# Will this change to a Trainium2 kernel pass its check?

The kernel runs 3 model parts in a row (pythia, phi, minicpm) on the 8 cores of one Trainium2 chip. It is written with Tile and Bass and kept as a source tree under src/, which a build step joins into one file. The check builds it, runs it in the instruction-level simulator with the race detector on, and compares the outputs with a reference. The source before the change passes.

## The change

~~~diff
--- a/src/common/buffers.py
+++ b/src/common/buffers.py
@@ -15,6 +15,6 @@
         self.mixT = self.place("mixT", [P, len(MIX), cfg.tokens])
     def open_hidden(self):
         self.hid = self.place("hid", [P, HIDDEN, self.cfg.tokens])
-    def wide(self, name, t):
-        return self.place(name, [P, WIDTH], at=t * WIDTH * 2)
+    def wide(self, name, i):
+        return self.place(name, [P, WIDTH], at=i * WIDTH * 2)
 
--- a/src/common/down.py
+++ b/src/common/down.py
@@ -1,13 +1,14 @@
 from src.common.dense import COLS, HIDDEN, MIX
 from src.common.evac import Evac
 from src.common.kit import P, WIDTH
-def down(kit, cfg, d, buf, weights, part):
+def down(kit, cfg, parts, buf, weights, order=range(WIDTH // COLS)):
     nc, evac = kit.nc, Evac(kit)
-    cols = cfg.columns(d)
     steps = [(buf.hid, j, j, P) for j in range(HIDDEN)] + [(buf.mixT, m, HIDDEN + m, n) for m, (_, n) in enumerate(MIX)]
-    for c in range(WIDTH // COLS):
-        bank = kit.arena.bank("mm", [P, COLS])
-        for i, (src, row, w, n) in enumerate(steps):
-            nc.tensor.matmul(bank[:], lhsT=src[:n, row, cols], rhs=weights[c][:n, w, :], start=i == 0, stop=i == len(steps) - 1)
-        evac.copy(part[:, c * COLS : (c + 1) * COLS], bank[:])
+    for c in order:
+        for d, part in parts.items():
+            bank = kit.arena.bank("mm", [P, COLS])
+            for i, (src, row, w, n) in enumerate(steps):
+                lhsT = src[:n, row, cfg.columns(d)]
+                nc.tensor.matmul(bank[:], lhsT=lhsT, rhs=weights[c][:n, w, :], start=i == 0, stop=i == len(steps) - 1)
+            evac.copy(part[:, c * COLS : (c + 1) * COLS], bank[:])
 
--- a/src/common/emit.py
+++ b/src/common/emit.py
@@ -1,7 +1,8 @@
+from src.common.exchange import LATE
 from src.common.kit import BF16, CORES, OWN, P, QUARTER
 def emit_rows(kit, y, landing, out):
     every = kit.arena.place(landing, [P, CORES, QUARTER], BF16)
-    kit.wire.gather(every[:], y)
+    kit.wire.gather(every[:], y, stream=LATE)
     rows = out.rearrange("(r t a) (q f) -> q t a r f", t=2, a=OWN, q=4)
     for q in range(4):
         for t in range(2):
--- a/src/common/exchange.py
+++ b/src/common/exchange.py
@@ -1,21 +1,18 @@
 from src.common.kit import CORES
 GROUP = [list(range(CORES))]
+LATE = "late"
 class Wire:
     def __init__(self, kit):
         self.kit = kit
-    def _cast(self, pairs, **pattern):
+    def _cast(self, pairs, stream=None, **pattern):
         tc, dsts = self.kit.tc, [d for d, _ in pairs]
-        with tc.collective(replica_groups=GROUP, shared_outs=dsts, sems=1) as cc:
+        with tc.collective(replica_groups=GROUP, shared_outs=dsts, sems=1, stream=stream) as cc:
             total = sum(cc.remote_dma_broadcast_einops(d, s, remote_sem=cc.sems[0], **pattern) for d, s in pairs)
             cc.wait_inc(cc.sems[0], total, acquire=dsts)
-    def scatter_tokens(self, dst, src):
-        self._cast([(dst, src)], rearrange="R (S a) c -> S (R a) c")
+    def scatter_tokens(self, dst, src, stream=None):
+        self._cast([(dst, src)], stream, rearrange="R (S a) c -> S (R a) c")
     def scatter(self, dst, src):
         self._cast([(dst, src)], rearrange="R p S f -> S p R f")
-    def gather_tokens(self, dst, src):
-        n = src.shape[1] // 2
-        pairs = [(dst[:, i : i + n], src[:, i : i + n]) for i in (0, n)]
-        self._cast(pairs, repeat="R p x m -> S p x R m")
-    def gather(self, dst, src):
-        self._cast([(dst, src)], repeat="R p f -> S p R f")
+    def gather(self, dst, src, stream=None):
+        self._cast([(dst, src)], stream, repeat="R p f -> S p R f")
 
--- a/src/common/layout.py
+++ b/src/common/layout.py
@@ -1,59 +1,88 @@
-RING = 93_952
 BANK_BYTES = 2048
-_A = RING
+_A, _B, _C, _D, _E = 0, 66_560, 117_760, 138_240, 158_720
+ARENA_BYTES = 196_096
+_UP = 10_240
+_DOWN = 13_312
 SBUF = {
-    "p_h_att": _A,
-    "p_h_mlp": _A + 20_480,
-    "p_x": _A + 40_960,
-    "p_qk": _A + 61_440,
-    "p_v": _A + 66_560,
-    "p_qkT": _A + 40_960,
-    "p_prob": _A + 49_152,
-    "p_probT": _A + 55_296,
-    "p_hid": _A + 69_120,
-    "p_mixT": _A + 79_360,
-    "p_part": _A,
-    "p_recv": _A + 20_480,
-    "p_resid0": _A + 61_440,
-    "p_resid1": _A + 64_000,
-    "p_y0": _A + 66_560,
-    "p_y1": _A + 67_840,
-    "p_bout": _A + 51_200,
-    "p_out0": _A + 51_200,
-    "p_out1": _A + 10_240,
-    "f_h": _A + 40_960,
-    "f_qk": _A,
-    "f_v": _A + 2_560,
-    "f_qkT": _A + 3_840,
-    "f_prob": _A + 20_480,
-    "f_probT": _A + 23_552,
-    "f_hid": _A + 69_120,
-    "f_mixT": _A + 79_360,
-    "f_part": _A + 51_200,
-    "f_recv": _A + 40_960,
-    "f_scaled": _A + 36_864,
-    "f_bout": _A + 36_864,
-    "f_resid": _A + 61_440,
-    "f_y": _A + 64_000,
-    "f_out": _A + 51_200,
+    "p_h_att": _A + 38_400,
+    "p_h_mlp": _C,
+    "p_x": _D,
+    "p_qk": _A + 58_880,
+    "p_v": _A + 64_000,
+    "p_qkT": _D,
+    "p_prob": _D + 8_192,
+    "p_probT": _D + 14_336,
+    "p_hid": _E,
+    "p_mixT": _E + 10_240,
+    "p_part": _E + 13_312,
+    "p_recv": _E + 23_552,
+    "p_resid0": _D + 10_240,
+    "p_resid1": _D + 12_800,
+    "p_bout": _D + 15_360,
+    "p_y0": _D + 17_920,
+    "p_y1": _D + 19_200,
+    "p_out0": _B + 51_200 - 10_240,
+    "p_out1": _B + 51_200 - 10_240,
+    "f_h_land": _C + 10_240,
+    "f_h": _D,
+    "f_scaled": _C + 10_240,
+    "f_qk": _E,
+    "f_v": _E + 2_560,
+    "f_qkT": _E + 3_840,
+    "f_prob": _C + 10_240,
+    "f_probT": _C + 13_312,
+    "f_hid": _E + 13_312,
+    "f_mixT": _E + 10_240,
+    "f_part": _E + 23_552,
+    "f_recv": _E,
+    "f_resid": _D + 10_240,
+    "f_bout": _D + 15_360,
+    "f_y": _D + 19_200,
+    "f_out": _E + 23_552,
     "m_latT": _A,
-    "m_shares": _A,
+    "m_shares": _B + 40_960,
+    **{f"p_wqkv{i}": _A + i * 9_600 for i in range(4)},
+    **{f"p_wup{i}": _B + i * _UP for i in range(5)},
+    **{f"p_wdown{i}": _A + i * _DOWN for i in range(5)},
+    **{f"f_wqkv{i}": _B + i * 9_600 for i in range(4)},
+    "f_wup0": _B + 38_400,
+    "f_wup1": _C,
+    **{f"f_wup{i + 2}": _A + i * _DOWN for i in range(3)},
+    **{f"f_wdown{i}": _A + (3 + i) * _DOWN for i in range(2)},
+    **{f"f_wdown{i + 2}": _B + i * _DOWN for i in range(3)},
+    "m_w_q": _C + 10_240,
+    "m_w_uk": _C + 29_440,
+    "m_lat0": _B + 39_936,
+    "m_rot0": _B + 48_128,
+    "m_w_kv": _B + 49_664,
+    **{f"m_lat{i + 1}": _B + i * _DOWN for i in range(3)},
+    **{f"m_rot{i + 1}": _B + i * _DOWN + 8_192 for i in range(3)},
+    "m_w_uv": _A + 3 * _DOWN,
+    "m_w_o": _A + 3 * _DOWN + 10_240,
+    "m_w_gate": _C,
+    "m_w_up": _A,
+    "m_w_down": _B,
 }
-def _stack(at, **sizes):
+def _stack(spans, **sizes):
+    spans = list(spans)
+    at, end = spans.pop(0)
     for name, size in sizes.items():
+        size = (size + 31) // 32 * 32
+        while at + size > end:
+            at, end = spans.pop(0)
         SBUF[f"m_{name}"] = at
-        at += (size + 31) // 32 * 32
-    return at
-ARENA_BYTES = _stack(
-    _A + 82_432,
-    x_send=1280, x_recv=1280, x_sum=320, mine=320, every=2560, rms_square=320, rms_scaled=320,
-    q_rows=320, q_send=960, q_every=960, q_rot=1280, rot_part=640, rot_out=320, key_out=32,
-    down=32, key=32, fresh=32, fresh_rows=2048, prob0=1280, prob1=1280, ctxT=640, mix=160, ukT=2560,
+        at += size
+_stack(
+    [(_E + 33_792, ARENA_BYTES), (_E + 18_432, _E + 23_552), (_E + 11_776, _E + 13_312), (_D + 12_800, _D + 15_360)],
+    x_recv=1280, x_sum=320, mine=320, q_rows=320, rot_part=640, rot_out=320, key_out=32, down=32, key=32, fresh=32,
+    every=2560, ukT=2560, ctxT=640, mix=160, fresh_rows=2048,
 )
+SBUF |= {"m_x_send": SBUF["m_fresh_rows"], "m_rms_square": SBUF["m_rot_part"], "m_rms_scaled": SBUF["m_rot_part"] + 320}
+SBUF |= {"m_q_every": SBUF["m_x_recv"], "m_q_rot": _D + 16_640, "m_q_send": _D + 15_360, "m_prob0": _C + 10_240 + 19_200, "m_prob1": _B + 38_400}
 _stack(
-    _A + 10_240,
-    mix_every=1280, att=320, att_every=2560, middle=1280, late_square=2560, late_scaled=2560, h=1280,
-    gate=1024, hid=512, share=1280, y=1280,
+    [(_A + 32_000, _A + 39_936), (_A + 62_976, _B), (_E + 20_992, _E + 23_552), (_D + 12_800, _D + 15_360)],
+    mix_every=1280, att=320, att_every=2560, middle=1280, h=1280, gate=1024,
+    late_square=2560, hid=512, late_scaled=2560, share=1280, y=1280,
 )
 BANKS = {
     "mm": (0, 1, 2, 3),
--- a/src/common/stream.py
+++ b/src/common/stream.py
@@ -1,19 +1,9 @@
 from src.common.kit import BF16
-from src.common.layout import RING
 class Stream:
     def __init__(self, kit):
-        self.kit, self.pos = kit, 0
-    def tile(self, name, shape):
-        size = 2
-        for n in shape[1:]:
-            size *= n
-        size = (size + 31) // 32 * 32
-        if self.pos + size > RING:
-            self.pos = 0
-        at, self.pos = self.pos, self.pos + size
-        return self.kit.arena.place(name, shape, BF16, at=at)
+        self.kit = kit
     def load(self, name, shape, parts):
-        tile = self.tile(name, shape)
+        tile = self.kit.arena.place(name, shape, BF16)
         for view, src in parts:
             self.kit.nc.sync.dma_start(out=view(tile), in_=src)
         return tile
--- a/src/minicpm/plan.py
+++ b/src/minicpm/plan.py
@@ -19,8 +19,9 @@
         self.w_uv = self.kit.stream.load("m_w_uv", [P, LAT_CHUNKS, WIDTH], [(lambda t: t[:], src)])
     def out(self):
         self.w_o = self._rows("w_o", OWN_COLS)
+    def gate(self):
+        self.w_gate = self._rows("w_gate", OWN_HIDDEN)
     def mlp(self):
-        self.w_gate = self._rows("w_gate", OWN_HIDDEN)
         self.w_up = self._rows("w_up", OWN_HIDDEN)
         src = self.kit.ins["minicpm_w_down"].rearrange("(i p) n -> p i n", p=HID_TILE)
         self.w_down = self.kit.stream.load("m_w_down", [P, HID_TILES, WIDTH], [(lambda t: t[:HID_TILE], src)])
--- a/src/phi/enter.py
+++ b/src/phi/enter.py
@@ -1,13 +1,20 @@
-from src.common.kit import BF16, CHUNKS, CORES, P
+from src.common.kit import BF16, CHUNKS, CORES, P, QUARTER
 from src.common.spread import BLOCKS, normalize_owned, turn_owned
 from src.phi.config import CFG
 class Input:
     def __init__(self, kit, y, small):
         rows = normalize_owned(kit, y, CFG.eps)
         mine = turn_owned(kit, rows, small.g_a, small.b_a)
+        land = kit.arena.place("f_h_land", [P, CORES, QUARTER], BF16)
+        kit.wire.gather(land[:], mine[:])
         self.every = kit.arena.place("f_h", [P, CHUNKS, CFG.tokens], BF16)
-        tokens = self.every[:].rearrange("p x (r m) -> p x r m", r=CORES)
-        kit.wire.gather_tokens(tokens, mine[:].rearrange("p (x m) -> p x m", x=CHUNKS))
+        self._sort(kit, land)
+    def _sort(self, kit, land):
+        nc = kit.nc
+        src = land[:].rearrange("p r (x m) -> p x r m", x=CHUNKS)
+        dst = self.every[:].rearrange("p x (r m) -> p x r m", r=CORES)
+        for copy, part in ((nc.vector.tensor_copy, slice(0, 10)), (nc.scalar.copy, slice(10, 16)), (nc.gpsimd.tensor_copy, slice(16, 20))):
+            copy(out=dst[:, part], in_=src[:, part])
     def tile(self, t, k):
         return self.all(k)[:, t * P : (t + 1) * P]
     def all(self, k):
--- a/src/phi/finish.py
+++ b/src/phi/finish.py
@@ -1,17 +1,17 @@
 from src.common.down import down
 from src.common.emit import emit_rows
+from src.common.exchange import LATE
 from src.common.fold import fold, residual
 from src.common.kit import BF16, P, QUARTER
 from src.common.loads import load_out_bias
 from src.phi.config import CFG
 def output(kit, buf, weights, x):
     resid = residual(kit, "f_resid", load_out_bias(kit, CFG), x)
-    recv = []
-    for d in range(CFG.tiles):
-        part = buf.wide("part", d)
-        down(kit, CFG, d, buf, weights, part)
-        recv.append(buf.wide("recv", d))
-        kit.wire.scatter_tokens(recv[-1][:], part[:])
+    parts = {d: buf.wide("part", d) for d in range(CFG.tiles)}
+    down(kit, CFG, parts, buf, weights, order=(2, 3, 4, 0, 1))
+    recv = [buf.wide("recv", d) for d in parts]
+    for d, part in parts.items():
+        kit.wire.scatter_tokens(recv[d][:], part[:], stream=LATE)
     y = kit.arena.place("f_y", [P, QUARTER], BF16)
     fold(kit, recv, resid, y)
     return y
--- a/src/pythia/finish.py
+++ b/src/pythia/finish.py
@@ -1,5 +1,6 @@
 from src.common.down import down
 from src.common.emit import emit_rows
+from src.common.exchange import LATE
 from src.common.fold import fold, residual
 from src.common.kit import BF16, P, QUARTER
 from src.common.loads import load_out_bias
@@ -9,12 +10,14 @@
     bias = load_out_bias(kit, CFG)
     return [residual(kit, f"p_resid{half}", bias, own_rows(kit, half)[:]) for half in range(2)]
 def half_output(kit, buf, weights, resid, half):
-    recv = []
-    for d in (2 * half, 2 * half + 1):
-        part = buf.wide("part", d)
-        down(kit, CFG, d, buf, weights, part)
-        recv.append(buf.wide("recv", d))
-        kit.wire.scatter_tokens(recv[-1][:], part[:])
+    parts = {2 * half + u: buf.wide("part", u) for u in range(2)}
+    recv = [buf.wide("recv", u) for u in range(2)]
+    if half:
+        down(kit, CFG, parts, buf, weights)
+    for u, (d, part) in enumerate(parts.items()):
+        if not half:
+            down(kit, CFG, {d: part}, buf, weights)
+        kit.wire.scatter_tokens(recv[u][:], part[:], stream=LATE if half else None)
     y = kit.arena.place(f"p_y{half}", [P, QUARTER], BF16)
     fold(kit, recv, resid[half], y)
     return y
--- a/src/schedule.py
+++ b/src/schedule.py
@@ -39,10 +39,14 @@
     finish.emit_half(kit, y1, 1)
     m = Weights(kit)
     cache = Cache(kit)
-    for b in range(SEQS):
+    m.key_up()
+    m.query()
+    cache.load(0)
+    m.latent()
+    for b in range(1, SEQS):
         cache.load(b)
-    for load in (m.key_up, m.query, m.latent, m.value_up, m.out, m.mlp):
-        load()
+    m.value_up()
+    m.out()
     m_small = MiniSmall(kit, pool)
     send = m_enter.partial_columns(kit, f, f_down, y0)
     x = m_enter.Input(kit, send, m_small)
@@ -55,6 +59,8 @@
     attend = Attend(kit, cache, Fresh(kit, x, m.w_kv, m_small), q)
     for b in range(SEQS):
         attend.sequence(b)
+    m.gate()
+    m.mlp()
     mixed = mix.mix_heads(kit, attend.ctxT, m.w_uv)
     middle = mix.middle(kit, mixed, m.w_o, x.rows())
     hid = m_mlp.gated(kit, middle, m, m_small)
~~~

## Review

The diff moves the loads m.gate and m.mlp behind the attention loop and replaces the ring allocator by fixed offsets. The question for src/schedule.py is in which order the tiles of the three models are placed and used.

~~~text
$ cat -n src/schedule.py | sed -n '1,80p'
1	from src.common.buffers import Buffers
2	from src.common.evac import Evac
3	from src.common.loads import load_down, load_projections, load_up
4	from src.minicpm import enter as m_enter, finish as m_finish, mix, mlp as m_mlp, query
5	from src.minicpm.attend import Attend
6	from src.minicpm.cache import Cache
7	from src.minicpm.config import SEQS
8	from src.minicpm.fresh import Fresh
9	from src.minicpm.plan import Small as MiniSmall, Weights
10	from src.phi import enter, finish as phi_finish, heads as phi_heads, mlp as phi_mlp
11	from src.phi.config import CFG as PHI
12	from src.phi.plan import Small as PhiSmall
13	from src.pythia import finish, heads, mlp, norm
14	from src.pythia.config import CFG as PYTHIA
15	from src.pythia.plan import Small as PythiaSmall
16	def run(kit, pool):
17	    p = Buffers(kit, PYTHIA)
18	    rows = norm.load_rows(kit, p)
19	    p_small = PythiaSmall(kit, pool)
20	    w_qkv = load_projections(kit, PYTHIA)
21	    w_up = load_up(kit, PYTHIA)
22	    norm.both_norms(kit, p, rows, p_small)
23	    heads.projections(kit, p, w_qkv, p_small)
24	    w_down = load_down(kit, PYTHIA)
25	    heads.attend(kit, p)
26	    mlp.hidden_layer(kit, p, w_up, p_small)
27	    resid = finish.residuals(kit)
28	    y0 = finish.half_output(kit, p, w_down, resid, 0)
29	    f, f_small = Buffers(kit, PHI), PhiSmall(kit, pool)
30	    h = enter.Input(kit, y0, f_small)
31	    y1 = finish.half_output(kit, p, w_down, resid, 1)
32	    finish.emit_half(kit, y0, 0)
33	    f_qkv = load_projections(kit, PHI)
34	    f_up = load_up(kit, PHI)
35	    phi_heads.projections(kit, f, h, f_qkv, f_small)
36	    f_down = load_down(kit, PHI)
37	    phi_heads.attend(kit, f)
38	    phi_mlp.hidden_layer(kit, f, h, f_up, f_small)
39	    finish.emit_half(kit, y1, 1)
40	    m = Weights(kit)
41	    cache = Cache(kit)
42	    for b in range(SEQS):
43	        cache.load(b)
44	    for load in (m.key_up, m.query, m.latent, m.value_up, m.out, m.mlp):
45	        load()
46	    m_small = MiniSmall(kit, pool)
47	    send = m_enter.partial_columns(kit, f, f_down, y0)
48	    x = m_enter.Input(kit, send, m_small)
49	    out = phi_finish.output(kit, f, f_down, y0[:])
50	    evac = Evac(kit)
51	    for b in range(SEQS):
52	        cache.turn(b, evac)
53	    ukT = query.turn_key_up(kit, m.w_uk)
54	    q = query.queries(kit, x, m.w_q, ukT, m_small)
55	    attend = Attend(kit, cache, Fresh(kit, x, m.w_kv, m_small), q)
56	    for b in range(SEQS):
57	        attend.sequence(b)
58	    mixed = mix.mix_heads(kit, attend.ctxT, m.w_uv)
59	    middle = mix.middle(kit, mixed, m.w_o, x.rows())
60	    hid = m_mlp.gated(kit, middle, m, m_small)
61	    m_finish.finish(kit, m_mlp.share(kit, hid, m.w_down), middle)
62	    phi_finish.emit(kit, out)
~~~

The order is printed: Pythia, Phi, then the MiniCPM loads at lines 40-45, and Phi output at line 49, after MiniCPM's input at lines 47-48 and before the rest of its body. Following layout.py from the diff, the question is whether each size depends on a shape that src/minicpm/plan.py shows.

~~~text
$ cat -n src/minicpm/plan.py | sed -n '1,60p'
1	from src.common.columns import columns
2	from src.common.kit import ALU, BF16, CHUNKS, F32, P, WIDTH
3	from src.minicpm.config import HID_TILE, HID_TILES, LAT_CHUNKS, LATENT, OWN_COLS, OWN_HEADS, OWN_HIDDEN, ROT, HEAD, NOPE
4	class Weights:
5	    def __init__(self, kit):
6	        self.kit = kit
7	    def _rows(self, name, cols, chunks=CHUNKS):
8	        src = self.kit.ins[f"minicpm_{name}"].rearrange("(k c) n -> c k n", k=chunks)
9	        return self.kit.stream.load(f"m_{name}", [P, chunks, cols], [(lambda t: t[:], src)])
10	    def key_up(self):
11	        src = self.kit.ins["minicpm_w_uk"].rearrange("(k c) h e -> c k (h e)", c=P)
12	        self.w_uk = self.kit.stream.load("m_w_uk", [P, LAT_CHUNKS, OWN_HEADS * NOPE], [(lambda t: t[:], src)])
13	    def query(self):
14	        self.w_q = self._rows("w_q", OWN_HEADS * HEAD)
15	    def latent(self):
16	        self.w_kv = self._rows("w_kv", LATENT + ROT)
17	    def value_up(self):
18	        src = self.kit.ins["minicpm_w_uv"].rearrange("(k c) h e -> c k (h e)", c=P)
19	        self.w_uv = self.kit.stream.load("m_w_uv", [P, LAT_CHUNKS, WIDTH], [(lambda t: t[:], src)])
20	    def out(self):
21	        self.w_o = self._rows("w_o", OWN_COLS)
22	    def mlp(self):
23	        self.w_gate = self._rows("w_gate", OWN_HIDDEN)
24	        self.w_up = self._rows("w_up", OWN_HIDDEN)
25	        src = self.kit.ins["minicpm_w_down"].rearrange("(i p) n -> p i n", p=HID_TILE)
26	        self.w_down = self.kit.stream.load("m_w_down", [P, HID_TILES, WIDTH], [(lambda t: t[:HID_TILE], src)])
27	class Small:
28	    def __init__(self, kit, pool):
29	        nc, ins = kit.nc, kit.ins
30	        vectors = [(n, ins[f"minicpm_{n}"]) for n in ("g_a", "g_m", "g_c")] + [(n, ins[f"phi_{n}"]) for n in ("b_o", "b_down")]
31	        cols = columns(kit, "m_cols", vectors, pool)
32	        self.g_a, self.g_m, self.g_c = (cols[n] for n in ("g_a", "g_m", "g_c"))
33	        self.b_out = pool.tile([P, CHUNKS], F32, name="m_bout", tag="m_bout")
34	        nc.vector.tensor_add(self.b_out[:], cols["b_o"], cols["b_down"])
35	        self.cos, self.sin = self._angles(kit, pool)
36	    def _angles(self, kit, pool):
37	        nc, out = kit.nc, []
38	        for n in ("cos", "sin"):
39	            row = kit.tmp("m_row", [1, 4, 2, ROT // 2], BF16)
40	            src = kit.ins[f"minicpm_{n}"].unsqueeze(1).to_broadcast([1, P // 16, ROT // 2])
41	            nc.sync.dma_start(out=row[:].rearrange("o g h n -> o (g h) n"), in_=src)
42	            if n == "sin":
43	                nc.vector.tensor_scalar(out=row[:, :, 0, :], in0=row[:, :, 0, :], scalar1=-1.0, scalar2=None, op0=ALU.mult)
44	            turned = kit.arena.bank("turn", [P, 1], BF16)
45	            nc.tensor.transpose(turned[:], row[:].rearrange("o g h n -> o (g h n)"), kit.consts.ident[:1, :1])
46	            col = pool.tile([P, 1], F32, name=f"m_{n}", tag=f"m_{n}")
47	            nc.vector.tensor_copy(out=col[:], in_=turned[:])
48	            out.append(col)
49	        return out
~~~

Plan.py lines 7-26 show the weight shapes in terms of constants, not their values. The open question is what the constants equal, and where arena.place and arena.bank are defined and which tiles each file places, as one list over src.

~~~text
$ grep -rnE '^(OWN_\w+|[A-Z_]+(, [A-Z_]+)*) = |^class |\.place\(|CFG = ' src
src/main.py:8:ALL = ("core_a", "core_b", "hbm")
src/pythia/norm.py:4:GROUP = 4
src/pythia/norm.py:14:    buf.h_att = buf.place("h_att", [P, CHUNKS, CFG.tokens])
src/pythia/norm.py:15:    buf.h_mlp = buf.place("h_mlp", [P, CHUNKS, CFG.tokens])
src/pythia/config.py:2:CFG = Dense(name="pythia", tag="p", tokens=512, rot=10)
src/pythia/plan.py:7:class Small:
src/pythia/finish.py:18:    y = kit.arena.place(f"p_y{half}", [P, QUARTER], BF16)
src/common/kit.py:4:ACT = mybir.ActivationFunctionType
src/common/kit.py:5:ALU = mybir.AluOpType
src/common/kit.py:6:X, XY = mybir.AxisListType.X, mybir.AxisListType.XY
src/common/kit.py:7:P = 128
src/common/kit.py:8:CORES = 8
src/common/kit.py:9:WIDTH = 2560
src/common/kit.py:10:CHUNKS = WIDTH // P
src/common/kit.py:11:QUARTER = WIDTH // 4
src/common/kit.py:12:HALF = QUARTER // 2
src/common/kit.py:13:OWN = P // CORES
src/common/kit.py:14:class Kit:
src/common/arena.py:3:class Arena:
src/common/spread.py:3:BLOCKS = QUARTER // P
src/common/spread.py:29:    scaled = kit.arena.place("f_scaled", [P, QUARTER], F32)
src/common/stream.py:3:class Stream:
src/common/stream.py:14:        return self.kit.arena.place(name, shape, BF16, at=at)
src/common/project.py:4:SPLIT = 3 * OWN_ATT // 2
src/common/evac.py:1:class Evac:
src/common/consts.py:3:MASKED = -1.0e30
src/common/consts.py:4:class Consts:
src/common/layout.py:1:RING = 93_952
src/common/layout.py:2:BANK_BYTES = 2048
src/common/layout.py:3:_A = RING
src/common/layout.py:4:SBUF = {
src/common/layout.py:47:ARENA_BYTES = _stack(
src/common/layout.py:58:BANKS = {
src/common/dense.py:3:HEADS = 4
src/common/dense.py:4:HEAD = 80
src/common/dense.py:5:OWN_ATT = HEADS * HEAD
src/common/dense.py:6:HIDDEN = 10
src/common/dense.py:7:PIECE = 5
src/common/dense.py:8:COLS = 512
src/common/dense.py:9:MIX = ((0, 128), (128, 128), (256, 64))
(131 lines in all)
~~~

The grep showed 40 of 131 lines: WIDTH 2560, P 128, QUARTER 640, HIDDEN 10, COLS 512, and class Arena in src/common/arena.py; MiniCPM constants were not among them. The lines of spread.py, finish.py and stream.py call arena.place. The question is how it places tiles that overlap.

~~~text
$ cat -n src/common/arena.py | sed -n '1,60p'
1	from src.common.kit import F32
2	from src.common.layout import BANK_BYTES, BANKS, SBUF
3	class Arena:
4	    def __init__(self, sbuf, psum):
5	        self.sbuf, self.psum = sbuf, psum
6	        self.turn = {}
7	        self.count = 0
8	    def place(self, name, shape, dtype, at=None):
9	        self.count += 1
10	        at = SBUF[name] if at is None else at
11	        return self.sbuf.tile(shape, dtype, name=name, tag=f"{name}_{self.count}", offset=at)
12	    def bank(self, role, shape, dtype=F32):
13	        self.count += 1
14	        banks = BANKS[role]
15	        turn = self.turn[role] = self.turn.get(role, -1) + 1
16	        return self.psum.tile(shape, dtype, name=role, tag=f"{role}_{self.count}", offset=banks[turn % len(banks)] * BANK_BYTES)
~~~

The constants of MiniCPM stay open from the previous grep, as plan.py line 3 imports them from src/minicpm/config.py. The question is what every line of that folder says about sizes, placements and constants.

~~~text
$ grep -rnE '^[A-Z_]+(, [A-Z_]+)* = |arena\.place|kit\.wire|arena\.bank' src/minicpm
src/minicpm/fresh.py:8:        acc = kit.arena.bank("m_q", [P, LAT_CHUNKS + 1, SEQS])
src/minicpm/fresh.py:13:        down = kit.arena.place("m_down", [P, LAT_CHUNKS, SEQS], F32)
src/minicpm/fresh.py:15:        key = kit.arena.place("m_key", [ROT, SEQS], BF16)
src/minicpm/fresh.py:17:        self.latT = kit.arena.place("m_fresh", [P, LAT_CHUNKS, SEQS], BF16)
src/minicpm/fresh.py:20:        self.rows = kit.arena.place("m_fresh_rows", [1, SEQS, LATENT], BF16)
src/minicpm/fresh.py:21:        turned = kit.arena.bank("turn", [1, SEQS, LATENT], BF16)
src/minicpm/mix.py:5:    acc = kit.arena.bank("m_mix", [P, PAIRS, SEQS])
src/minicpm/mix.py:10:    mine = kit.arena.place("m_mix", [P, PAIRS * SEQS], BF16)
src/minicpm/mix.py:12:    every = kit.arena.place("m_mix_every", [P, CORES, PAIRS, SEQS], BF16)
src/minicpm/mix.py:13:    kit.wire.gather(every[:].rearrange("p r i t -> p r (i t)"), mine[:])
src/minicpm/mix.py:17:    acc = kit.arena.bank("m_att", [P, BANDS, TOKENS])
src/minicpm/mix.py:23:    mine = kit.arena.place("m_att", [P, BANDS * TOKENS], BF16)
src/minicpm/mix.py:25:    every = kit.arena.place("m_att_every", [P, CORES, BANDS * TOKENS], BF16)
src/minicpm/mix.py:26:    kit.wire.gather(every[:], mine[:])
src/minicpm/mix.py:28:    out = kit.arena.place("m_middle", [P, CHUNKS, TOKENS], BF16)
src/minicpm/query.py:3:PARTS = LAT_CHUNKS + 1
src/minicpm/query.py:6:    out = kit.arena.place("m_ukT", [NOPE, OWN_HEADS, LAT_CHUNKS, P], BF16)
src/minicpm/query.py:8:        turned = kit.arena.bank("turn", [NOPE, OWN_HEADS, P], BF16)
src/minicpm/query.py:15:    q = arena.bank("m_q", [HEAD, OWN_HEADS, TOKENS])
src/minicpm/query.py:19:    rows = kit.arena.place("m_q_rows", [HEAD, OWN_HEADS, TOKENS], BF16)
src/minicpm/query.py:21:    lat = arena.bank("m_lat", [P, LAT_CHUNKS, OWN_HEADS, TOKENS])
src/minicpm/query.py:25:    send = kit.arena.place("m_q_send", [P, CORES, PARTS, SEQS, OWN_HEADS], BF16)
src/minicpm/query.py:32:    every = kit.arena.place("m_q_every", [P, CORES, PARTS, SEQS, OWN_HEADS], BF16)
src/minicpm/query.py:34:    kit.wire.scatter(flat(every), flat(send))
src/minicpm/query.py:38:    both = kit.arena.bank("m_rot", [P, 2, 256])
src/minicpm/query.py:41:    part = kit.arena.place("m_rot_part", [P, n], F32)
src/minicpm/query.py:43:    out = kit.arena.place(name, [P, n], BF16)
src/minicpm/config.py:2:TOKENS = 32
src/minicpm/config.py:3:SEQS = TOKENS // CORES
src/minicpm/config.py:4:HEADS = 40
src/minicpm/config.py:5:OWN_HEADS = HEADS // CORES
src/minicpm/config.py:6:NOPE, ROT = 64, 32
src/minicpm/config.py:7:HEAD = NOPE + ROT
src/minicpm/config.py:8:LATENT = 256
src/minicpm/config.py:9:LAT_CHUNKS = LATENT // P
src/minicpm/config.py:10:PAST = 2048
src/minicpm/config.py:11:BLOCKS = PAST // P
src/minicpm/config.py:12:OWN_COLS = 320
src/minicpm/config.py:13:BAND = 64
src/minicpm/config.py:14:BANDS = OWN_COLS // BAND
(82 lines in all)
~~~

Arena.place takes the offset from SBUF or from at= and hands it to sbuf.tile (arena.py lines 10-11), and config.py lines 2-14 give TOKENS 32, LATENT 256 and OWN_COLS 320. Overlap and order then rest on Tile, and the diff hands exchange.py a new stream argument. Where do the docs describe the stream of a collective?

~~~text
$ grep -rnE '\bstream\b' docs
(library or docs, not printed)
~~~

Where in lib/concourse is the stream argument of collective handled, and which code orders collectives of different streams?

~~~text
$ grep -rnE 'stream *[:=]|\[stream\]|stream_|offset overlap|overlapping offset' lib/concourse
(library or docs, not printed)
~~~

The greps pointed to docs/trainium-docs/programming-models/02-tile.md lines 311 and 329. What do the rules around them say about different streams, placed overlapping tiles and waits on later instructions?

~~~text
$ cat -n docs/trainium-docs/programming-models/02-tile.md | sed -n '262,340p'
(library or docs, not printed)
~~~

By page 02-tile.md line 281, when two tiles of one pool share bytes, a write to the later one is held until the users of the earlier one are through. The diff puts m_w_up, m_w_down and m_w_gate beside the m_ stacks, so which hidden sizes and further placements does src/minicpm hold?

~~~text
$ grep -rnE 'OWN_HIDDEN|HID_TILE|m_lat|m_rot0|prob|shares|f"m_|tile\(|stage|rms|rows\(' src/minicpm
src/minicpm/fresh.py:3:from src.minicpm.enter import rms_columns
src/minicpm/fresh.py:18:        rms_columns(kit, self.latT[:], down[:], small.g_c, SEQS, "m_rms")
src/minicpm/query.py:21:    lat = arena.bank("m_lat", [P, LAT_CHUNKS, OWN_HEADS, TOKENS])
src/minicpm/config.py:15:OWN_HIDDEN = 800
src/minicpm/config.py:16:HID_TILE = 100
src/minicpm/config.py:17:HID_TILES = OWN_HIDDEN // HID_TILE
src/minicpm/mlp.py:2:from src.minicpm.config import HID_TILE, HID_TILES, TOKENS
src/minicpm/mlp.py:3:from src.minicpm.enter import rms_columns
src/minicpm/mlp.py:8:    rms_columns(kit, h[:], x[:], small.g_m, TOKENS, "m_late")
src/minicpm/mlp.py:9:    banks = [kit.arena.bank("m_hid", [HID_TILE, HID_TILES, TOKENS]) for _ in range(2)]
src/minicpm/mlp.py:11:        for i in range(HID_TILES):
src/minicpm/mlp.py:13:                nc.tensor.matmul(bank[:, i, :], lhsT=weights[:, k, i * HID_TILE : (i + 1) * HID_TILE], rhs=h[:, k, :], start=k == 0, stop=k == CHUNKS - 1)
src/minicpm/mlp.py:14:    gate = kit.arena.place("m_gate", [HID_TILE, HID_TILES, TOKENS], F32)
src/minicpm/mlp.py:16:    out = kit.arena.place("m_hid", [HID_TILE, HID_TILES, TOKENS], BF16)
src/minicpm/mlp.py:28:            for i in range(HID_TILES):
src/minicpm/mlp.py:29:                nc.tensor.matmul(out, lhsT=hid[:, i, :], rhs=w_down[:HID_TILE, i, cols], start=i == 0, stop=i == HID_TILES - 1)
src/minicpm/plan.py:3:from src.minicpm.config import HID_TILE, HID_TILES, LAT_CHUNKS, LATENT, OWN_COLS, OWN_HEADS, OWN_HIDDEN, ROT, HEAD, NOPE
src/minicpm/plan.py:7:    def _rows(self, name, cols, chunks=CHUNKS):
src/minicpm/plan.py:9:        return self.kit.stream.load(f"m_{name}", [P, chunks, cols], [(lambda t: t[:], src)])
src/minicpm/plan.py:14:        self.w_q = self._rows("w_q", OWN_HEADS * HEAD)
src/minicpm/plan.py:16:        self.w_kv = self._rows("w_kv", LATENT + ROT)
src/minicpm/plan.py:21:        self.w_o = self._rows("w_o", OWN_COLS)
src/minicpm/plan.py:23:        self.w_gate = self._rows("w_gate", OWN_HIDDEN)
src/minicpm/plan.py:24:        self.w_up = self._rows("w_up", OWN_HIDDEN)
src/minicpm/plan.py:25:        src = self.kit.ins["minicpm_w_down"].rearrange("(i p) n -> p i n", p=HID_TILE)
src/minicpm/plan.py:26:        self.w_down = self.kit.stream.load("m_w_down", [P, HID_TILES, WIDTH], [(lambda t: t[:HID_TILE], src)])
src/minicpm/plan.py:33:        self.b_out = pool.tile([P, CHUNKS], F32, name="m_bout", tag="m_bout")
src/minicpm/plan.py:46:            col = pool.tile([P, 1], F32, name=f"m_{n}", tag=f"m_{n}")
src/minicpm/enter.py:35:        rms_columns(kit, self.mine[:, 1], self.mine[:, 0], small.g_a, SEQS, "m_rms")
src/minicpm/enter.py:42:    def rows(self):
src/minicpm/enter.py:44:def rms_columns(kit, out, x, gain, tokens, at):
src/minicpm/enter.py:50:    part = kit.tmp("rms_part", [P, TOKENS], F32)[:, :tokens]
src/minicpm/enter.py:52:    rstd = inv_std(kit, sum_partitions(kit, part), EPS, scale=1.0 / (chunks * P), tag=f"rms_rstd{tokens}")
src/minicpm/finish.py:6:    every = kit.arena.place("m_shares", [P, CORES, QUARTER], BF16)
src/minicpm/cache.py:13:            out.append(stream.load(f"m_{name}{b}", [P, BLOCKS, width], [(lambda t: t[:], src)]))
src/minicpm/cache.py:16:        at = SBUF["m_latT"] + b * (LAT_CHUNKS * PAST + BLOCKS // FOUR * P) * 2
src/minicpm/cache.py:17:        latT = kit.arena.place("m_latT", [P, LAT_CHUNKS, PAST], BF16, at=at)
src/minicpm/attend.py:25:        prob, last = self._exp(b, score, fresh)
src/minicpm/attend.py:26:        self._context(b, prob, last)
src/minicpm/attend.py:65:        prob = kit.arena.place(f"m_prob{b % 2}", [P, 2, HALF * HEADS], BF16)
(44 lines in all)
~~~

Config.py lines 15-17 give 800, 100 and 8, so m_w_gate takes 20*800*2 = 32000 bytes to 149760, below m_share at 151040; m_w_up ends at 32000, where m_mix_every begins; m_w_down ends at 107520, where m_shares begins. ARENA_BYTES, 196096 now, comes from the diff. Which pools and sizes stand beside it, what does kit.tmp place, and how is collective called elsewhere?

~~~text
$ grep -rnE 'ARENA_BYTES|tile_pool|_pool\(|kit\.tmp\(|def tmp|collective\(|sems|load_out_bias|wire\.|TileContext' src
src/pythia/plan.py:17:    rows = kit.tmp("row0", [P, QUARTER], BF16, bufs=1)
src/pythia/finish.py:5:from src.common.loads import load_out_bias
src/pythia/finish.py:9:    bias = load_out_bias(kit, CFG)
src/pythia/finish.py:17:        kit.wire.scatter_tokens(recv[-1][:], part[:])
src/common/norm.py:5:    stats = kit.tmp(f"bn{n}", [P, n, 6], F32)
src/common/norm.py:8:    mv = kit.tmp("moments", [P, 2], F32)
src/common/norm.py:17:    total = kit.tmp(f"{tag}_in", shape, F32)
src/common/norm.py:19:    out = kit.tmp(tag, shape, F32)
src/common/kit.py:20:    def tmp(self, tag, shape, dtype, bufs=2):
src/common/spread.py:10:    mid = kit.tmp("own_mean", [P, 1], F32)
src/common/spread.py:12:    gap = kit.tmp("own_gap", [P, 1], F32)
src/common/spread.py:14:    spread = kit.tmp("own_spread", [P, 1], F32)
src/common/spread.py:19:    out = kit.tmp("row0", [P, QUARTER], BF16, bufs=1)
src/common/spread.py:32:    out = kit.tmp("row1", [P, QUARTER], BF16, bufs=1)
src/common/columns.py:7:    rows = kit.tmp("col_rows", [total, P], BF16, bufs=1)
src/common/layout.py:47:ARENA_BYTES = _stack(
src/common/attention.py:14:        sums = kit.tmp("softmax_sums", [P, HEADS], F32, bufs=4)
src/common/attention.py:22:        inv = kit.tmp("softmax_inv", [P, HEADS], F32, bufs=4)
src/common/attention.py:24:        rows = kit.tmp("mix_rows", [P, OWN_ATT], BF16)
src/common/attention.py:35:        top = kit.tmp("softmax_top", [P, 1], F32, bufs=4)
src/common/attention.py:37:        shift = kit.tmp("softmax_shift", [P, 1], F32, bufs=4)
src/common/exchange.py:8:        with tc.collective(replica_groups=GROUP, shared_outs=dsts, sems=1) as cc:
src/common/exchange.py:9:            total = sum(cc.remote_dma_broadcast_einops(d, s, remote_sem=cc.sems[0], **pattern) for d, s in pairs)
src/common/exchange.py:10:            cc.wait_inc(cc.sems[0], total, acquire=dsts)
src/common/loads.py:36:def load_out_bias(kit, cfg):
src/common/loads.py:38:    rows = [kit.tmp(f"row{i}", [P, QUARTER], BF16, bufs=1) for i in range(2)]
src/common/rotary.py:13:    parts = [kit.tmp(f"rot{i}", [P, heads * 16], F32, bufs=1)[:, : heads * n].rearrange("p (h n) -> p h n", n=n) for i in range(4)]
src/common/emit.py:4:    kit.wire.gather(every[:], y)
src/phi/enter.py:10:        kit.wire.gather_tokens(tokens, mine[:].rearrange("p (x m) -> p x m", x=CHUNKS))
src/phi/finish.py:5:from src.common.loads import load_out_bias
src/phi/finish.py:8:    resid = residual(kit, "f_resid", load_out_bias(kit, CFG), x)
src/phi/finish.py:14:        kit.wire.scatter_tokens(recv[-1][:], part[:])
src/minicpm/mix.py:13:    kit.wire.gather(every[:].rearrange("p r i t -> p r (i t)"), mine[:])
src/minicpm/mix.py:26:    kit.wire.gather(every[:], mine[:])
src/minicpm/query.py:34:    kit.wire.scatter(flat(every), flat(send))
src/minicpm/plan.py:39:            row = kit.tmp("m_row", [1, 4, 2, ROT // 2], BF16)
src/minicpm/enter.py:28:        kit.wire.scatter(recv[:], send[:].rearrange("p s k t -> p s (k t)"))
src/minicpm/enter.py:37:        kit.wire.gather(self.every[:].rearrange("p r x k t -> p r (x k t)"), self.mine[:].rearrange("p x k t -> p (x k t)"))
src/minicpm/enter.py:50:    part = kit.tmp("rms_part", [P, TOKENS], F32)[:, :tokens]
src/minicpm/finish.py:7:    kit.wire.gather(every[:], mine[:])
(45 lines in all)
~~~

What Tile does with a second stream is open. Which lines of lib/concourse/tile.py define collective, its stream and its handshake on shared_outs?

~~~text
$ grep -rnE 'stream|shared_outs|def collective|handshake' lib/concourse/tile.py
(library or docs, not printed)
~~~

By tile.py lines 623-624, collectives on the same groups but in another stream use a separate token and separate barrier semaphores. Does the barrier of a second stream still cover bytes that an earlier collective of another stream used, such as p_recv, and when may the source of a send be overwritten, such as m_x_send by m_fresh_rows?

~~~text
$ cat -n lib/concourse/tile.py | sed -n '613,692p'
(library or docs, not printed)
~~~

By tile.py lines 623-627, the only things that order a second stream on the same groups against the first are a ring slot or a kept semaphore that both use, and the DMA queues common to them; by lines 632-637, Tile gives a send without local_sem one of its own DMA-complete semaphores; exchange.py passes none. For p_recv, the lines did not show fully how the ready signal follows a peer's fold. Which result does the check give?

## Verdict

1. The change replaces the weight ring by fixed offsets, delays m_w_gate, m_w_up and m_w_down, splits some gathers and scatters onto stream LATE, and regroups down().
2. MiniCPM bytes: 20*800*2 = 32000 (plan.py 7-9, config.py 15). m_w_up ends at 32000, where m_mix_every starts. m_w_gate runs from 117760 to 149760, below the stack at 151040. m_w_down takes 8*2560*2 = 40960 from 66560 and ends at 107520, the start of m_shares. The latent turns take 4*9216 = 36864 (cache.py 16), below m_w_uv at 39936. These pairs do not overlap.
3. Some of the cache and weight loads traced at schedule.py 42-45 land on f_wdown tiles still read at lines 47 and 49. Page 02-tile.md line 281 makes such a write wait for the earlier users. No printed line makes those users need the later loads, but the scheduler's queue order was not read, so a deadlock stays open and likely absent.
4. Aliases: m_fresh_rows lies on m_x_send, whose send has no local_sem (exchange.py 9), so Tile tracks its end.
5. Streams: LATE, on the same groups, has a separate barrier and token (tile.py 623-627). Both halves of Pythia scatter into the same p_recv bytes. The ready signal likely follows the local fold; this stays open.
6. ARENA_BYTES is 196096 in the diff; the other pools were not read, so memory stays open. The LATE overlap weighs most, and it likely comes out ordered.

Forecast: passes.

## The check

~~~text
tile_stack_pythia_phi_minicpm_b.py: 44 modules, 1263 lines
Relative error of output 0 in the simulator: 3.958e-03
Relative error of output 1 in the simulator: 5.832e-03
Relative error of output 2 in the simulator: 7.488e-03
1 passed
~~~

## What the pass rests on

The check passed with errors up to 7.488e-03, but does not say why. The diff traces m.gate() after the attention loop, and layout puts m_w_gate at 117760-149760, over m_prob0 at 147200. The question for src/minicpm/attend.py is where m_prob0 is placed, who writes and reads it, and how the context follows from it.

~~~text
$ cat -n src/minicpm/attend.py | sed -n '12,84p'
12	    def _spread_rotary(self):
13	        kit, nc = self.kit, self.kit.nc
14	        out = kit.arena.place("m_q_rot", [P, SEQS, FOUR, HEADS], BF16)
15	        nc.gpsimd.memset(out[:], 0.0)
16	        for g in range(FOUR):
17	            rows = slice(g * ROT, (g + 1) * ROT)
18	            view = out[rows, :, g, :].rearrange("p b (r h) -> p b r h", r=CORES)
19	            src = self.q[rows, :, LAT_CHUNKS].rearrange("p r b h -> p b r h")
20	            (nc.vector.tensor_copy if g % 2 else nc.scalar.copy)(out=view, in_=src)
21	        return out
22	    def sequence(self, b):
23	        score, fresh = self._scores(b)
24	        self._subtract_top(score, fresh)
25	        prob, last = self._exp(b, score, fresh)
26	        self._context(b, prob, last)
27	    def _scores(self, b):
28	        nc, cache = self.kit.nc, self.cache
29	        score = self.kit.arena.bank("m_score", [P, 2, 512])
30	        for i in range(BLOCKS // FOUR):
31	            at = i % 2 * FOUR * HEADS
32	            out = score[:, i // 2, at : at + FOUR * HEADS]
33	            rhs = self.rot[:, b].rearrange("p g h -> p (g h)")
34	            nc.tensor.matmul(out, lhsT=cache.rotT[b][:, i, :], rhs=rhs, start=i % 2 == 0, stop=False, skip_group_check=True)
35	        for i in range(BLOCKS):
36	            out = score[:, i // HALF, i % HALF * HEADS : (i % HALF + 1) * HEADS]
37	            for c in range(LAT_CHUNKS):
38	                lhsT = cache.latT[b][:, c, i * P : (i + 1) * P]
39	                nc.tensor.matmul(out, lhsT=lhsT, rhs=self.query(b, c), start=False, stop=c == LAT_CHUNKS - 1, skip_group_check=True)
40	        fresh = self.kit.arena.bank("m_fresh", [1, HEADS])
41	        for c in range(LAT_CHUNKS):
42	            nc.tensor.matmul(fresh[:], lhsT=self.fresh.latT[:, c, b : b + 1], rhs=self.query(b, c), start=c == 0, stop=False)
43	        rows = slice(0, ROT)
44	        nc.tensor.matmul(fresh[:], lhsT=self.fresh.keyT[rows, b : b + 1], rhs=self.query(b, LAT_CHUNKS, rows), start=False, stop=True)
45	        return score, fresh
46	    def _subtract_top(self, score, fresh):
47	        kit, nc = self.kit, self.kit.nc
48	        part = kit.tmp("m_top_part", [P, HEADS], F32)
49	        used = score[:, :, : HALF * HEADS].rearrange("p x (i h) -> p h x i", h=HEADS)
50	        nc.vector.tensor_reduce(out=part[:], in_=used, axis=XY, op=ALU.max)
51	        nc.vector.tensor_max(part[:1, :], part[:1, :], fresh[:])
52	        turned = kit.arena.bank("m_top", [HEADS, P])
53	        nc.tensor.transpose(turned[:], part[:], kit.consts.ident32[:])
54	        top = kit.tmp("m_top", [HEADS, 1], F32)
55	        nc.vector.tensor_reduce(out=top[:], in_=turned[:], axis=X, op=ALU.max)
56	        minus = kit.tmp("m_minus", [HEADS, HEADS], BF16)
57	        nc.vector.tensor_scalar(out=minus[:], in0=kit.consts.ident32[:HEADS, :HEADS], scalar1=top[:], scalar2=-1.0, op0=ALU.mult, op1=ALU.mult)
58	        ones = kit.consts.ones
59	        for x in range(2):
60	            rhs = minus[:].unsqueeze(1).to_broadcast([HEADS, HALF, HEADS])
61	            nc.tensor.matmul(score[:, x, : HALF * HEADS], lhsT=ones[:HEADS, :], rhs=rhs, start=False, stop=True, skip_group_check=True)
62	        nc.tensor.matmul(fresh[:], lhsT=ones[:HEADS, :1], rhs=minus[:], start=False, stop=True, skip_group_check=True)
63	    def _exp(self, b, score, fresh):
64	        kit, nc = self.kit, self.kit.nc
65	        prob = kit.arena.place(f"m_prob{b % 2}", [P, 2, HALF * HEADS], BF16)
66	        nc.scalar.activation(out=prob[:], in_=score[:, :, : HALF * HEADS], func=ACT.Exp, scale=SCALE)
67	        last = kit.tmp("m_last", [1, HEADS], BF16)
68	        nc.scalar.activation(out=last[:], in_=fresh[:], func=ACT.Exp, scale=SCALE)
69	        return prob, last
70	    def _context(self, b, prob, last):
71	        kit, nc, ones = self.kit, self.kit.nc, self.kit.consts.ones
72	        acc = kit.arena.bank("m_ctx", [P, LAT_CHUNKS + 1, HEADS])
73	        for c in range(LAT_CHUNKS + 1):
74	            cols = slice(c * P, (c + 1) * P)
75	            for i in range(BLOCKS):
76	                lhsT = self.cache.lat[b][:, i, cols] if c < LAT_CHUNKS else ones[:]
77	                nc.tensor.matmul(acc[:, c, :], lhsT=lhsT, rhs=prob[:, i // HALF, i % HALF * HEADS : (i % HALF + 1) * HEADS], start=i == 0, stop=False)
78	            lhsT = self.fresh.rows[:, b, cols] if c < LAT_CHUNKS else ones[:1, :]
79	            nc.tensor.matmul(acc[:, c, :], lhsT=lhsT, rhs=last[:], start=False, stop=True)
80	        inv = kit.tmp("m_inv", [P, HEADS], F32)
81	        nc.vector.reciprocal(inv[:], acc[:, LAT_CHUNKS, :])
82	        shape = [P, LAT_CHUNKS, HEADS]
83	        nc.vector.tensor_tensor(out=self.ctxT[:, b], in0=acc[:, :LAT_CHUNKS, :], in1=inv[:].unsqueeze(1).to_broadcast(shape), op=ALU.mult)
~~~

The code in src/minicpm/mix.py takes attend.ctxT in schedule.py after the loop. The question is whether the input of the gated layer, and so the last reader of m_w_gate, depends on the attention context.

~~~text
$ cat -n src/minicpm/mix.py | sed -n '1,36p'
1	from src.common.kit import ALU, BF16, CHUNKS, CORES, P
2	from src.minicpm.config import BAND, BANDS, LAT_CHUNKS, NOPE, PAIRS, SEQS, TOKENS
3	def mix_heads(kit, ctxT, w_uv):
4	    nc = kit.nc
5	    acc = kit.arena.bank("m_mix", [P, PAIRS, SEQS])
6	    for h in range(2 * PAIRS):
7	        out = acc[h % 2 * NOPE : (h % 2 + 1) * NOPE, h // 2, :]
8	        for c in range(LAT_CHUNKS):
9	            nc.tensor.matmul(out, lhsT=w_uv[:, c, h * NOPE : (h + 1) * NOPE], rhs=ctxT[:, :, c, h], start=c == 0, stop=c == LAT_CHUNKS - 1)
10	    mine = kit.arena.place("m_mix", [P, PAIRS * SEQS], BF16)
11	    nc.vector.tensor_copy(out=mine[:], in_=acc[:].rearrange("p i t -> p (i t)"))
12	    every = kit.arena.place("m_mix_every", [P, CORES, PAIRS, SEQS], BF16)
13	    kit.wire.gather(every[:].rearrange("p r i t -> p r (i t)"), mine[:])
14	    return every
15	def middle(kit, mix, w_o, rows):
16	    nc = kit.nc
17	    acc = kit.arena.bank("m_att", [P, BANDS, TOKENS])
18	    for m in range(BANDS):
19	        for half in range(2):
20	            out = acc[half * BAND : (half + 1) * BAND, m, :]
21	            for k in range(PAIRS):
22	                nc.tensor.matmul(out, lhsT=w_o[:, k, m * BAND : (m + 1) * BAND], rhs=mix[:, :, k, :], start=k == 0, stop=k == PAIRS - 1)
23	    mine = kit.arena.place("m_att", [P, BANDS * TOKENS], BF16)
24	    nc.vector.tensor_copy(out=mine[:], in_=acc[:].rearrange("p m t -> p (m t)"))
25	    every = kit.arena.place("m_att_every", [P, CORES, BANDS * TOKENS], BF16)
26	    kit.wire.gather(every[:], mine[:])
27	    bands = every[:].rearrange("p r (m s t) -> p (r m) s t", m=BANDS, t=SEQS)
28	    out = kit.arena.place("m_middle", [P, CHUNKS, TOKENS], BF16)
29	    view = out[:].rearrange("p k (s t) -> p k s t", t=SEQS)
30	    for half, engine in enumerate((nc.vector, nc.gpsimd)):
31	        mine = slice(half * BAND, (half + 1) * BAND)
32	        engine.tensor_add(view[mine], bands[mine, half::2], rows[mine])
33	    return out
~~~

Attend.py line 65 places m_prob0 and line 77 reads it into the context; mix.py lines 9 and 22 carry that context through ctxT and mix to middle, which mlp.py line 13 multiplies by the gate weights after its norm at line 8. So the order of the loads is tested: what does the build make of m.gate() traced ahead of the attention loop?

m.gate() stands behind the attention loop, and m_w_gate (117760 to 149760) covers m_prob0 at 147200. Traced ahead of the loop, m_prob0 would be the later tile there, so its first write must wait until the matmuls at mlp.py line 13 have read m_w_gate. Those need middle, middle needs the context from attend.py line 83, and that context reads m_prob0 at line 77. The slot of m_prob0 and the release of m_w_gate then wait on each other, and Tile's scheduler should stop the build with a deadlock.

~~~diff
--- a/src/schedule.py
+++ b/src/schedule.py
@@ -57,9 +57,9 @@
     ukT = query.turn_key_up(kit, m.w_uk)
     q = query.queries(kit, x, m.w_q, ukT, m_small)
     attend = Attend(kit, cache, Fresh(kit, x, m.w_kv, m_small), q)
+    m.gate()
     for b in range(SEQS):
         attend.sequence(b)
-    m.gate()
     m.mlp()
     mixed = mix.mix_heads(kit, attend.ctxT, m.w_uv)
     middle = mix.middle(kit, mixed, m.w_o, x.rows())
~~~

A deadlock at the build is likely: Tile's scheduler should report that m_prob0 waits for a slot on whose bytes m_w_gate is live. The 8 cores should never run.

~~~text
tile_stack_pythia_phi_minicpm_b.py: 44 modules, 1263 lines
E   concourse.bass_interp.DeadlockException: Deadlock detected!
E   Tile m_w_up_3834 (needed by I-3835, InstDMACopy from src/common/stream.py:8) is waiting for a slot of tag 'm_w_up_373' of pool 'arena' (bufs=1); live tiles on the bytes of that tag's free slots: m_latT_3039, m_rotT_3040.
E   Tile m_score_3610 (needed by I-3611, InstMatmult from src/minicpm/attend.py:34) is waiting for a slot of tag 'm_score_363' of pool 'banks' (bufs=1); live tiles on the bytes of that tag's free slots: m_score_3386.
E   Tile m_prob0_3439 (needed by I-3440, InstActivation from src/minicpm/attend.py:66) is waiting for a slot of tag 'm_prob0_356' of pool 'arena' (bufs=1); live tiles on the bytes of that tag's free slots: m_w_gate_3384.
E   Tile m_fresh_3759 (needed by I-3760, InstMatmult from src/minicpm/attend.py:42) is waiting for a slot of tag 'm_fresh_369' of pool 'banks' (bufs=1); live tiles on the bytes of that tag's free slots: m_fresh_3647.
E   If tiles on the same bytes must be live at the same time, give one of them other bytes, for example with offset= or a larger ring window.
Core 0 deadlocked waiting for tile slot m_w_up_3834 (space=SB, bytes=4096000, tag=Some("m_w_up_373_arena_95")) in I-3835
Core 0 deadlocked waiting for tile slot m_score_3610 (space=PSUM, bytes=524288, tag=Some("m_score_363_banks_98")) in I-3611
Core 0 deadlocked waiting for tile slot m_prob0_3439 (space=SB, bytes=163840, tag=Some("m_prob0_356_arena_95")) in I-3440
Core 0 deadlocked waiting for tile slot m_fresh_3759 (space=PSUM, bytes=262144, tag=Some("m_fresh_369_banks_98")) in I-3760
(cores stuck: [0]; every core's waits and its program are in check.log)
1 failed
~~~

## Why

The changed layout puts m_w_gate (117760 to 149760) over m_prob0 at 147200, and src/schedule.py traces m.gate() after the attention loop; that run passed. With m.gate() ahead of the loop, Tile's scheduler stopped the build: m_prob0 waited for a slot on whose bytes m_w_gate was live. The gate matmuls (mlp.py line 13) need the attention context, which attend.py line 77 computes from m_prob0, so neither could go first. The runs isolate only this order, not the LATE stream, the m_fresh_rows alias or the loads over f_wdown tiles. In these runs m_w_gate on m_prob0's bytes deadlocked when traced before m_prob0, whose result its readers need, and held when traced after it, while the source before the change traced it first in a ring below 93952, on other bytes than m_prob0.

Read before the verdict: src/schedule.py:1-80, src/minicpm/plan.py:1-60, src/common/arena.py:1-60, docs/trainium-docs/programming-models/02-tile.md:262-340, lib/concourse/tile.py:613-692.
